# Will this change to a Trainium2 kernel pass its check?

The kernel runs 3 model parts in a row (aimv2, helium, llama1b) on the 8 cores of one Trainium2 chip. It is written with Tile and Bass and kept as a source tree under src/, which a build step joins into one file. The check builds it, runs it in the instruction-level simulator with the race detector on, and compares the outputs with a reference. The source before the change passes.

## The change

~~~diff
--- a/src/aimv2/plan.py
+++ b/src/aimv2/plan.py
@@ -39,7 +39,7 @@
     Buffer("a.y_rows", (KD * P,), BF16, "a.rows", END, TILES),
 ]
 IN, QK, V = (0, 1, 2, 5), (3, 4, 6, 7), (0, 1)
-SCORE, PT, MIX = (2, 5), (6, 7), (3, 4)
+SCORE, PT, MIX = (2, 5), (6, 7), (3, 1)
 OUT, SUMS = (0,), (2,)
 GATE, UP, HIDT, DOWN = (3, 5), (4,), (0,), (0, 1)
 FOLD, ROWS = (2,), (0, 1)
--- a/src/order.py
+++ b/src/order.py
@@ -9,11 +9,11 @@
     ("a.query_key", 1, 3, "act"), ("a.query_key", 0, 2, "act"),
     ("a.scores", 1), ("a.values", 0, "act"), ("a.scores", 2), ("a.values", 1, "dve"), ("a.query_key", 0, 3, "dve"), ("a.values", 2, "act"), ("a.norm", 1), ("a.values", 3, "dve"), ("a.turn_p", 1, "dve"),
     ("a.scores", 3), ("a.norm", 2), ("a.mix", 1), ("a.turn_p", 2, "act"), ("a.norm", 3), ("a.mix", 2), ("a.turn_p", 3, "dve"), ("g.turn",), ("a.mix", 3), ("a.gains", "a.w_g", 0), ("a.scores", 0), ("a.gains", "a.w_g", 1),
-    ("a.project", 1), ("a.gains", "a.w_u", 0), ("a.project", 2), ("a.gains", "a.w_u", 1), ("a.project", 3), ("load", 3), ("a.norm", 0), ("a.turn_p", 0, "act"), ("a.mix", 0), ("load", 6), ("h.diagonals",), ("consts.more", "select"), ("consts.more", "swap"), ("consts.more", "causal"),
-    ("a.squares_x1", 1), ("a.gate", 1), ("a.root_x1", 1), ("a.up", 1), ("a.activate", 1), ("a.squares_x1", 2), ("a.gate", 2), ("a.finish", 1), ("a.turn_hid", 1), ("a.root_x1", 2), ("a.down", 1), ("load", 3), ("a.up", 2), ("a.activate", 2), ("a.squares_x1", 3), ("a.gate", 3), ("a.finish", 2), ("a.turn_hid", 2), ("a.root_x1", 3), ("a.down", 2), ("core",), ("load", 2), ("a.fold", 1), ("a.project", 0), ("load", 1), ("a.up", 3), ("a.activate", 3),
-    ("h.fold", 0, "act"), ("h.fold", 1, "act"), ("a.finish", 3), ("h.fold", 2, "dve"), ("a.turn_hid", 3), ("h.fold", 3, "act"), ("a.down", 3), ("load", 1), ("h.fold", 4, "act"), ("h.first.tables",), ("h.fold", 5, "dve"), ("h.fold", 6, "act"), ("a.fold", 2), ("load", 2), ("h.fold", 7, "dve"),
-    ("h.squares", 0), ("h.first.query_key",), ("h.first.values",), ("h.root", 0), ("h.first.swap",), ("a.squares_x1", 0), ("a.gate", 0), ("h.first.scale",), ("h.first.rotate",), ("h.first.attend",), ("a.root_x1", 0), ("h.first.mix",), ("load", 2), ("h.multiply", 0), ("h.scale", 0), ("a.activate", 0), ("h.rotate", 0), ("a.fold", 3), ("load", 2), ("h.squares", 1), ("h.multiply", 1), ("h.turn", 0), ("h.root", 1), ("h.scale", 1), ("h.rotate", 1), ("h.scores", 0, 0), ("h.scores", 0, 1), ("h.first.collect",), ("load", 4), ("a.up", 0), ("h.turn", 1), ("h.norm", 0, 0), ("h.norm", 0, 1), ("h.turn_p", 0, 0, "act"), ("h.turn_p", 0, 1, "dve"), ("h.scores", 1, 0), ("h.scores", 1, 1), ("a.finish", 0), ("h.mix", 0), ("h.send_mix", 0), ("load", 4), ("h.squares", 2), ("h.multiply", 2), ("h.root", 2), ("a.turn_hid", 0),
+    ("a.project", 1), ("a.gains", "a.w_u", 0), ("warm", 2, 6), ("a.project", 2), ("a.gains", "a.w_u", 1), ("warm", 2, 6), ("a.project", 3), ("load", 9), ("warm", 3, 6), ("h.diagonals",), ("consts.more", "select"), ("consts.more", "swap"), ("consts.more", "causal"),
+    ("a.squares_x1", 1), ("a.gate", 1), ("a.up", 1), ("a.root_x1", 1), ("a.activate", 1), ("a.squares_x1", 2), ("a.gate", 2), ("a.finish", 1), ("a.turn_hid", 1), ("a.root_x1", 2), ("a.down", 1), ("load", 3), ("a.norm", 0), ("a.up", 2), ("a.turn_p", 0, "act"), ("a.activate", 2), ("a.squares_x1", 3), ("a.mix", 0), ("a.gate", 3), ("a.finish", 2), ("a.turn_hid", 2), ("a.root_x1", 3), ("core",), ("a.fold", 1), ("load", 4), ("a.down", 2), ("a.up", 3), ("a.activate", 3),
+    ("h.fold", 0, "act"), ("h.fold", 1, "act"), ("a.finish", 3), ("h.fold", 2, "dve"), ("a.turn_hid", 3), ("h.fold", 3, "act"), ("h.fold", 4, "act"), ("a.down", 3), ("h.first.tables",), ("h.fold", 5, "dve"), ("h.fold", 6, "act"), ("h.fold", 7, "dve"), ("a.fold", 2), ("load", 3),
+    ("h.squares", 0), ("h.first.query_key",), ("h.first.values",), ("h.root", 0), ("h.first.swap",), ("a.project", 0), ("h.first.scale",), ("h.first.rotate",), ("h.first.attend",), ("h.first.mix",), ("h.multiply", 0), ("h.scale", 0), ("h.rotate", 0), ("a.fold", 3), ("load", 3), ("h.squares", 1), ("h.multiply", 1), ("h.first.collect",), ("h.turn", 0), ("h.root", 1), ("h.scale", 1), ("h.scores", 0, 0), ("h.scores", 0, 1), ("h.rotate", 1), ("a.squares_x1", 0), ("a.gate", 0), ("a.root_x1", 0), ("h.norm", 0, 0), ("h.norm", 0, 1), ("h.turn", 1), ("h.turn_p", 0, 0, "act"), ("h.turn_p", 0, 1, "dve"), ("a.activate", 0), ("h.scores", 1, 0), ("h.scores", 1, 1), ("h.mix", 0), ("h.send_mix", 0), ("load", 6), ("a.up", 0), ("h.squares", 2),
     ("consts.more", "turn64"), ("consts.more", "lower"), ("consts.more", "upper"), ("l.clear",), ("consts.more", "pick"),
-    ("l.gather",), ("h.scale", 2), ("l.turn_keys", 0, "act"), ("h.norm", 1, 0), ("h.norm", 1, 1), ("l.root",), ("l.multiply",), ("h.turn_p", 1, 0, "act"), ("h.turn_p", 1, 1, "act"), ("a.down", 0), ("l.scale",), ("h.rotate", 2), ("h.mix", 1), ("h.send_mix", 1), ("load", 4), ("l.rotate",), ("l.turn_keys", 1, "dve"), ("h.turn", 2), ("l.spread",), ("l.turn_keys", 2, "act"), ("l.turn_keys", 3, "dve"), ("h.scores", 2, 0), ("h.scores", 2, 1), ("l.turn_keys", 4, "act"), ("l.turn_keys", 5, "dve"), ("h.norm", 2, 0), ("h.norm", 2, 1), ("l.turn_keys", 6, "act"), ("l.turn_keys", 7, "dve"), ("h.turn_p", 2, 0, "act"), ("h.turn_p", 2, 1, "act"), ("l.score",), ("h.mix", 2), ("h.send_mix", 2), ("l.softmax",), ("h.project", 0), ("h.send", 0), ("l.turn",), ("l.own",), ("l.mix",), ("l.project",), ("a.fold", 0), ("h.project", 1), ("h.send", 1), ("a.rows", 1, "act"), ("a.rows", 2, "act"), ("h.project", 2), ("h.send", 2), ("a.rows", 3, "act"), ("h.write", 0), ("l.add_up",), ("h.write", 1), ("a.rows", 0, "dve"), ("h.write", 2),
+    ("l.gather",), ("a.finish", 0), ("h.norm", 1, 0), ("h.norm", 1, 1), ("l.root",), ("l.multiply",), ("a.turn_hid", 0), ("h.turn_p", 1, 0, "act"), ("h.turn_p", 1, 1, "act"), ("l.scale",), ("h.multiply", 2), ("h.root", 2), ("l.rotate",), ("h.scale", 2), ("h.mix", 1), ("h.send_mix", 1), ("load", 6), ("l.turn_keys", 0, "act"), ("l.spread",), ("h.rotate", 2), ("a.down", 0), ("l.turn_keys", 1, "dve"), ("l.turn_keys", 2, "act"), ("h.turn", 2), ("l.turn_keys", 3, "dve"), ("l.turn_keys", 4, "act"), ("h.scores", 2, 0), ("h.scores", 2, 1), ("l.turn_keys", 5, "dve"), ("l.turn_keys", 6, "act"), ("l.turn_keys", 7, "dve"), ("l.score",), ("h.norm", 2, 0), ("h.norm", 2, 1), ("l.softmax",), ("h.turn_p", 2, 0, "act"), ("h.turn_p", 2, 1, "act"), ("h.project", 0), ("h.send", 0), ("l.turn",), ("l.own",), ("l.mix",), ("h.mix", 2), ("h.send_mix", 2), ("l.project",), ("a.fold", 0), ("h.project", 1), ("h.send", 1), ("a.rows", 1, "act"), ("a.rows", 2, "act"), ("h.project", 2), ("h.send", 2), ("a.rows", 3, "act"), ("h.write", 0), ("l.add_up",), ("h.write", 1), ("a.rows", 0, "dve"), ("h.write", 2),
 ]
 
~~~

## Review

The change moves MIX from banks (3, 4) to (3, 1) in plan.py and reorders order.py, with new "warm" steps. What does src/order.py hold before the change?

~~~text
$ cat -n src/order.py | sed -n '1,60p'
1	ORDER = [
2	    ("consts.first",), ("columns.first",), ("load", 12, False), ("columns",),
3	    ("zero", 0, "act"), ("zero", 1, "dve"), ("zero", 2, "dve"), ("zero", 3, "dve"), ("open",), ("warm", 11, 7), ("g.cast",),
4	    ("a.squares", 0), ("a.squares", 1), ("a.squares", 2), ("a.squares", 3), ("a.root", 0), ("warm", 4, 7),
5	    ("a.scale", 0), ("a.root", 1), ("a.turn", 0, 0, "dve"), ("a.scale", 1), ("warm", 2, 7), ("a.root", 2), ("a.turn", 0, 1, "dve"),
6	    ("a.scale", 2), ("a.turn", 1, 1, "act"), ("a.root", 3), ("a.turn", 1, 0, "dve"), ("a.residual",), ("warm", 1, 7),
7	    ("a.scale", 3), ("a.query_key", 1, 0, "dve"), ("a.turn", 2, 1, "act"), ("a.turn", 2, 0, "dve"), ("a.query_key", 1, 1, "dve"),
8	    ("a.turn", 3, 1, "act"), ("a.turn", 3, 0, "dve"), ("a.query_key", 0, 1, "dve"), ("a.query_key", 0, 0, "dve"), ("a.query_key", 1, 2, "act"),
9	    ("a.query_key", 1, 3, "act"), ("a.query_key", 0, 2, "act"),
10	    ("a.scores", 1), ("a.values", 0, "act"), ("a.scores", 2), ("a.values", 1, "dve"), ("a.query_key", 0, 3, "dve"), ("a.values", 2, "act"), ("a.norm", 1), ("a.values", 3, "dve"), ("a.turn_p", 1, "dve"),
11	    ("a.scores", 3), ("a.norm", 2), ("a.mix", 1), ("a.turn_p", 2, "act"), ("a.norm", 3), ("a.mix", 2), ("a.turn_p", 3, "dve"), ("g.turn",), ("a.mix", 3), ("a.gains", "a.w_g", 0), ("a.scores", 0), ("a.gains", "a.w_g", 1),
12	    ("a.project", 1), ("a.gains", "a.w_u", 0), ("a.project", 2), ("a.gains", "a.w_u", 1), ("a.project", 3), ("load", 3), ("a.norm", 0), ("a.turn_p", 0, "act"), ("a.mix", 0), ("load", 6), ("h.diagonals",), ("consts.more", "select"), ("consts.more", "swap"), ("consts.more", "causal"),
13	    ("a.squares_x1", 1), ("a.gate", 1), ("a.root_x1", 1), ("a.up", 1), ("a.activate", 1), ("a.squares_x1", 2), ("a.gate", 2), ("a.finish", 1), ("a.turn_hid", 1), ("a.root_x1", 2), ("a.down", 1), ("load", 3), ("a.up", 2), ("a.activate", 2), ("a.squares_x1", 3), ("a.gate", 3), ("a.finish", 2), ("a.turn_hid", 2), ("a.root_x1", 3), ("a.down", 2), ("core",), ("load", 2), ("a.fold", 1), ("a.project", 0), ("load", 1), ("a.up", 3), ("a.activate", 3),
14	    ("h.fold", 0, "act"), ("h.fold", 1, "act"), ("a.finish", 3), ("h.fold", 2, "dve"), ("a.turn_hid", 3), ("h.fold", 3, "act"), ("a.down", 3), ("load", 1), ("h.fold", 4, "act"), ("h.first.tables",), ("h.fold", 5, "dve"), ("h.fold", 6, "act"), ("a.fold", 2), ("load", 2), ("h.fold", 7, "dve"),
15	    ("h.squares", 0), ("h.first.query_key",), ("h.first.values",), ("h.root", 0), ("h.first.swap",), ("a.squares_x1", 0), ("a.gate", 0), ("h.first.scale",), ("h.first.rotate",), ("h.first.attend",), ("a.root_x1", 0), ("h.first.mix",), ("load", 2), ("h.multiply", 0), ("h.scale", 0), ("a.activate", 0), ("h.rotate", 0), ("a.fold", 3), ("load", 2), ("h.squares", 1), ("h.multiply", 1), ("h.turn", 0), ("h.root", 1), ("h.scale", 1), ("h.rotate", 1), ("h.scores", 0, 0), ("h.scores", 0, 1), ("h.first.collect",), ("load", 4), ("a.up", 0), ("h.turn", 1), ("h.norm", 0, 0), ("h.norm", 0, 1), ("h.turn_p", 0, 0, "act"), ("h.turn_p", 0, 1, "dve"), ("h.scores", 1, 0), ("h.scores", 1, 1), ("a.finish", 0), ("h.mix", 0), ("h.send_mix", 0), ("load", 4), ("h.squares", 2), ("h.multiply", 2), ("h.root", 2), ("a.turn_hid", 0),
16	    ("consts.more", "turn64"), ("consts.more", "lower"), ("consts.more", "upper"), ("l.clear",), ("consts.more", "pick"),
17	    ("l.gather",), ("h.scale", 2), ("l.turn_keys", 0, "act"), ("h.norm", 1, 0), ("h.norm", 1, 1), ("l.root",), ("l.multiply",), ("h.turn_p", 1, 0, "act"), ("h.turn_p", 1, 1, "act"), ("a.down", 0), ("l.scale",), ("h.rotate", 2), ("h.mix", 1), ("h.send_mix", 1), ("load", 4), ("l.rotate",), ("l.turn_keys", 1, "dve"), ("h.turn", 2), ("l.spread",), ("l.turn_keys", 2, "act"), ("l.turn_keys", 3, "dve"), ("h.scores", 2, 0), ("h.scores", 2, 1), ("l.turn_keys", 4, "act"), ("l.turn_keys", 5, "dve"), ("h.norm", 2, 0), ("h.norm", 2, 1), ("l.turn_keys", 6, "act"), ("l.turn_keys", 7, "dve"), ("h.turn_p", 2, 0, "act"), ("h.turn_p", 2, 1, "act"), ("l.score",), ("h.mix", 2), ("h.send_mix", 2), ("l.softmax",), ("h.project", 0), ("h.send", 0), ("l.turn",), ("l.own",), ("l.mix",), ("l.project",), ("a.fold", 0), ("h.project", 1), ("h.send", 1), ("a.rows", 1, "act"), ("a.rows", 2, "act"), ("h.project", 2), 
18	]
~~~

Which files does src hold?

~~~text
$ wc -l src/*
    1 src/NAME
   26 src/aimv2/attend.py
   18 src/aimv2/config.py
   56 src/aimv2/ffn.py
   11 src/aimv2/fold.py
   24 src/aimv2/loads.py
   23 src/aimv2/norm_in.py
   14 src/aimv2/outproj.py
   11 src/aimv2/output.py
   45 src/aimv2/plan.py
   19 src/aimv2/qkv.py
  206 src/build.py
   19 src/chunks.py
   77 src/common/arena.py
   36 src/common/columns.py
   51 src/common/consts.py
   13 src/common/dims.py
   56 src/common/exchange.py
   17 src/common/kit.py
    4 src/common/matmul.py
   28 src/common/norm.py
    9 src/common/order.py
   38 src/common/pipeline.py
   10 src/common/rope.py
    9 src/common/softmax.py
   21 src/common/stream.py
   12 src/common/transpose.py
    8 src/common/warm.py
   30 src/helium/attend.py
   17 src/helium/config.py
   72 src/helium/first.py
   21 src/helium/fold.py
   17 src/helium/loads.py
   19 src/helium/outproj.py
   51 src/helium/plan.py
   31 src/helium/qkv.py
   12 src/llama1b/cache.py
   18 src/llama1b/config.py
   17 src/llama1b/loads.py
   26 src/llama1b/mix.py
   28 src/llama1b/outproj.py
   44 src/llama1b/plan.py
   42 src/llama1b/qkv.py
   45 src/llama1b/scores.py
   25 src/main.py
   18 src/order.py
   17 src/received.py
    7 src/schedule.py
  111 src/steps.py
 1530 total
~~~

src/order.py is one list of step tuples; it showed no consumer. Which code consumes ("load", n) and ("warm", n, m)?

~~~text
$ cat -n src/steps.py | sed -n '1,80p'
1	from src import received
2	from src.aimv2 import attend as a_attend
3	from src.aimv2 import ffn as a_ffn
4	from src.aimv2 import fold as a_fold
5	from src.aimv2 import loads as a_loads
6	from src.aimv2 import norm_in as a_in
7	from src.aimv2 import outproj as a_out
8	from src.aimv2 import output as a_output
9	from src.aimv2 import qkv as a_qkv
10	from src.aimv2.plan import IN
11	from src.common import columns, warm
12	from src.helium import attend as h_attend
13	from src.helium import first as h_first
14	from src.helium import fold as h_fold
15	from src.helium import loads as h_loads
16	from src.helium import outproj as h_out
17	from src.helium import qkv as h_qkv
18	from src.llama1b import cache as l_cache
19	from src.llama1b import loads as l_loads
20	from src.llama1b import mix as l_mix
21	from src.llama1b import outproj as l_out
22	from src.llama1b import qkv as l_qkv
23	from src.llama1b import scores as l_scores
24	LOADS = [
25	    a_loads.tokens,
26	    a_loads.projections,
27	    a_loads.output,
28	    a_loads.hidden,
29	    h_loads.projections,
30	    h_loads.output,
31	    l_loads.projections,
32	    l_loads.keys,
33	    l_loads.values,
34	    l_loads.output,
35	]
36	STEPS = {
37	    "load": lambda kit, *args: kit.stream.load(*args),
38	    "columns.first": columns.load_first,
39	    "columns": columns.load,
40	    "zero": received.zero,
41	    "open": received.open_all,
42	    "core": lambda kit: setattr(kit, "core", kit.nc.sync.partition_id()),
43	    "warm": warm.warm,
44	    "consts.first": lambda kit: kit.const.first(),
45	    "consts.more": lambda kit, name: kit.const.more(name),
46	    "g.cast": columns.cast,
47	    "g.turn": lambda kit: columns.turn(kit, IN),
48	    "a.residual": a_loads.residual,
49	    "a.squares": a_in.squares,
50	    "a.root": a_in.root,
51	    "a.scale": a_in.scale,
52	    "a.turn": a_in.turn,
53	    "a.query_key": a_qkv.query_key,
54	    "a.values": a_qkv.values,
55	    "a.scores": a_attend.scores,
56	    "a.norm": a_attend.norm,
57	    "a.turn_p": a_attend.turn_p,
58	    "a.mix": a_attend.mix,
59	    "a.project": a_out.project,
60	    "a.gains": a_ffn.gains,
61	    "a.squares_x1": a_ffn.squares,
62	    "a.root_x1": a_ffn.root,
63	    "a.gate": a_ffn.gate,
64	    "a.up": a_ffn.up,
65	    "a.activate": a_ffn.activate,
66	    "a.finish": a_ffn.finish,
67	    "a.turn_hid": a_ffn.turn_hid,
68	    "a.down": a_ffn.down,
69	    "a.fold": a_fold.fold,
70	    "a.rows": a_output.write,
71	    "h.first.tables": h_first.tables,
72	    "h.first.query_key": h_first.query_key,
73	    "h.first.values": h_first.values,
74	    "h.first.swap": h_first.swap,
75	    "h.first.scale": h_first.scale,
76	    "h.first.rotate": h_first.rotate,
77	    "h.first.attend": h_first.attend,
78	    "h.first.mix": h_first.mix,
79	    "h.first.collect": h_first.collect,
80	    "h.diagonals": h_fold.diagonals,
~~~

Steps are named here: load goes to kit.stream.load and warm to warm.warm. How does the arena place a buffer and guard its reuse?

~~~text
$ cat -n src/common/arena.py | sed -n '1,77p'
1	from typing import NamedTuple
2	from src.common.dims import BANK, P, PSUM, SIZE
3	LIMIT = 190 * 1024
4	START, END = "start", "end"
5	class Buffer(NamedTuple):
6	    name: str
7	    shape: tuple
8	    dtype: object
9	    born: str
10	    dies: str
11	    count: int = 1
12	    rows: int = P
13	    shared: bool = False
14	    @property
15	    def bytes(self):
16	        n = SIZE[self.dtype]
17	        for d in self.shape:
18	            n *= d
19	        return -(-n // 32) * 32
20	    def life(self, index, order):
21	        def places(steps):
22	            if steps in (START, END):
23	                return [-1 if steps == START else len(order)]
24	            if steps.startswith("load:"):
25	                return loading(*map(int, steps.split(":")[1:]), order)
26	            every = self.count == 1 or self.shared
27	            mine = [i for i, s in enumerate(order) if s[0] in steps.split() and (every or s[1] == index)]
28	            assert mine, f"{self.name}: no step {steps} {index}"
29	            return mine
30	        return min(places(self.born)), max(places(self.dies))
31	def loading(first, end, order):
32	    places, done = [], 0
33	    for i, step in enumerate(order):
34	        if step[0] == "load":
35	            if done < end and done + step[1] > first:
36	                places.append(i)
37	            done += step[1]
38	    return places
39	def lay_out(buffers, order):
40	    placed, offsets = [], {}
41	    todo = [(b, i, *b.life(i, order)) for b in buffers for i in range(b.count)]
42	    todo.sort(key=lambda x: (x[2] - x[3], -x[0].bytes))
43	    for b, i, lo, hi in todo:
44	        assert lo <= hi, (b.name, i)
45	        start = 0
46	        for s, e in sorted((s, e) for s, e, l, h in placed if l <= hi and lo <= h):
47	            if start + b.bytes <= s:
48	                break
49	            start = max(start, e)
50	        placed.append((start, start + b.bytes, lo, hi))
51	        offsets[b.name, i] = start
52	    return offsets, max(e for _, e, _, _ in placed)
53	class Arena:
54	    def __init__(self, tc, stack, buffers, order):
55	        names = [b.name for b in buffers]
56	        assert len(set(names)) == len(names), "two buffers share a name"
57	        self.buffers = {b.name: b for b in buffers}
58	        self.offsets, top = lay_out(buffers, order)
59	        assert top <= LIMIT, f"the plan needs {top} bytes of SBUF"
60	        self.sbuf = stack.enter_context(tc.tile_pool(name="arena", bufs=1))
61	        self.psum = stack.enter_context(tc.tile_pool(name="banks", bufs=1, space=PSUM))
62	        self.tiles, self.turn = {}, {}
63	    def __call__(self, name, index=0):
64	        if (name, index) not in self.tiles:
65	            b = self.buffers[name]
66	            assert index < b.count, (name, index)
67	            label = name.replace(".", "_") + f"_{index}"
68	            self.tiles[name, index] = self.sbuf.tile([b.rows, *b.shape], b.dtype, name=label, offset=self.offsets[name, index])
69	        return self.tiles[name, index]
70	    def all_of(self, name):
71	        return [self(name, i) for i in range(self.buffers[name].count)]
72	    def tile_of(self, view):
73	        return next(t for t in self.tiles.values() if t[:].tensor.name == view.tensor.name)
74	    def bank(self, ring, shape, dtype):
75	        turn = self.turn[ring] = self.turn.get(ring, -1) + 1
76	        index = ring[turn % len(ring)]
77	        return self.psum.tile(list(shape), dtype, name=f"bank{index}", offset=index * BANK)
~~~

The chunks file turns names into load numbers. What do src/chunks.py lines hold?

~~~text
$ grep -rnE '.*' src/chunks.py
1:CHUNKS = (
2:    ("a.tokens", 4),
3:    ("a.projections", 3),
4:    ("a.output", 1),
5:    ("a.hidden", 7),
6:    ("h.projections", 9),
7:    ("h.output", 4),
8:    ("l.projections", 6),
9:    ("l.keys", 4),
10:    ("l.values", 4),
11:    ("l.output", 4),
12:)
13:def loads(name):
14:    at = 0
15:    for other, n in CHUNKS:
16:        if other == name:
17:            return f"load:{at}:{at + n}"
18:        at += n
19:    raise KeyError(name)
~~~

The aimv2 ffn stages are among those moved. Which banks and tiles do they use?

~~~text
$ cat -n src/aimv2/ffn.py | sed -n '1,56p'
1	from functools import partial
2	from src.aimv2.config import D, EPS, HC, KD, KH, ROOT, rows_of
3	from src.aimv2.plan import DOWN, GATE, HIDT, SUMS, UP
4	from src.common.dims import ACT, ALU, BF16, F32, P, cols
5	from src.common.exchange import SCATTER
6	from src.common.matmul import accumulate
7	from src.common.pipeline import Job
8	from src.common.norm import root_of_slots, squares_of_slots
9	from src.common.transpose import copy_out
10	def gains(kit, name, half):
11	    w, g, n = kit.arena(name, half), kit.arena("g.aimv2_g_m")[:, 0, :], KD // 2
12	    for k in range(n):
13	        kit.nc.vector.tensor_scalar(w[:, k, :], w[:, k, :], g[:, half * n + k : half * n + k + 1], None, ALU.mult)
14	def squares(kit, t):
15	    squares_of_slots(kit, kit.arena("a.sq", t), kit.arena("a.x1_all", t))
16	def root(kit, t):
17	    root_of_slots(kit, kit.arena("a.rms", t)[:, 0:1], kit.arena("a.sq", t)[:], SUMS, D, EPS)
18	def multiply(kit, t, weight, ring):
19	    arena = kit.arena
20	    x, n, bank = arena("a.x1_all", t), KD // 2, arena.bank(ring, [P, HC], F32)
21	    accumulate(kit, bank[:], [(x[:, k, :], arena(weight, k // n)[:, k % n, :]) for k in range(KD)])
22	    return bank
23	def gate(kit, t):
24	    kit.notes["gate", t] = multiply(kit, t, "a.w_g", GATE)
25	def up(kit, t):
26	    kit.notes["up", t] = multiply(kit, t, "a.w_u", UP)
27	def activate(kit, t):
28	    arena, nc, rms = kit.arena, kit.nc, kit.arena("a.rms", t)
29	    half, square, g = rms[:, 1:2], rms[:, 2:3], kit.notes["gate", t]
30	    nc.vector.tensor_scalar(half, rms[:, 0:1], ROOT / 2, None, ALU.mult)
31	    nc.vector.tensor_scalar(square, half, half, 2.0, ALU.mult, ALU.mult)
32	    tanh, lin = arena("a.tanh", t), arena("a.gate", t)
33	    nc.scalar.activation(tanh[:], g[:], ACT.Tanh, scale=half)
34	    nc.vector.scalar_tensor_tensor(lin[:], tanh[:], 1.0, g[:], ALU.add, ALU.mult)
35	def finish(kit, t):
36	    square, u = kit.arena("a.rms", t)[:, 2:3], kit.notes["up", t]
37	    kit.nc.vector.scalar_tensor_tensor(kit.arena("a.hid", t)[:], kit.arena("a.gate", t)[:], square, u[:], ALU.mult, ALU.mult)
38	def turn_hid(kit, t):
39	    hid, hidT = kit.arena("a.hid", t), kit.arena("a.hidT", t)
40	    bank = kit.arena.bank(HIDT, [P, KH, P], BF16)
41	    for f in range(KH):
42	        n = rows_of(f)
43	        kit.nc.tensor.transpose(bank[:n, f, :], hid[:, f * P : f * P + n], kit.const.eye[:])
44	    full = HC // P
45	    copy_out(kit, hidT[:, :full, :], bank[:, :full, :], "dve")
46	    copy_out(kit, hidT[: rows_of(full), full, :], bank[: rows_of(full), full, :], "act")
47	def down(kit, t):
48	    arena, jobs = kit.arena, []
49	    hidT, part = arena("a.hidT", t), arena("a.part", t)
50	    for half, engine in enumerate(("dve", "act")):
51	        bank, out = arena.bank(DOWN, [P, D // 2], F32), part[:, half * 4 : half * 4 + 4, :]
52	        pairs = [(hidT[: rows_of(f), f, :], arena("a.w_d", f)[: rows_of(f), cols(half, D // 2)]) for f in range(KH)]
53	        full = bank[:].rearrange("p (r c) -> p r c", c=P)
54	        jobs.append(Job(bank, bank[:], pairs).to(engine, partial(copy_out, kit, out, full, engine), part))
55	    kit.last_message = kit.pipelines.run("down", jobs)
56	    kit.exchange.send(arena("a.part_all", t)[:], part[:], SCATTER)
~~~

The attend stages use MIX, whose banks changed. What does src/aimv2/attend.py do with SCORE, PT and MIX?

~~~text
$ grep -rnE '.*' src/aimv2/attend.py
1:from src.aimv2.config import T, TILES
2:from src.aimv2.plan import MIX, PT, SCORE
3:from src.common.dims import BF16, F32, P, cols
4:from src.common.exchange import SPREAD
5:from src.common.matmul import accumulate
6:from src.common.softmax import exponents, normalise
7:from src.common.transpose import copy_out, flip
8:def scores(kit, t):
9:    arena = kit.arena
10:    bank = arena.bank(SCORE, [P, T], F32)
11:    accumulate(kit, bank[:], [(arena("a.qT")[:, cols(t)], arena("a.kT")[:])])
12:    exponents(kit, arena("a.p", t)[:], bank[:], arena("a.soft", t))
13:def norm(kit, t):
14:    normalise(kit, kit.arena("a.p", t)[:], kit.arena("a.soft", t))
15:def turn_p(kit, t, engine):
16:    p = kit.arena("a.p", t)
17:    bank = kit.arena.bank(PT, [P, TILES, P], BF16)
18:    flip(kit, bank, [p[:, cols(j)] for j in range(TILES)])
19:    copy_out(kit, kit.arena("a.pT", t)[:], bank[:], engine)
20:def mix(kit, t):
21:    arena = kit.arena
22:    pT, v, out = arena("a.pT", t), arena("a.v"), arena("a.mix", t)
23:    bank = arena.bank(MIX, [P, P], F32)
24:    accumulate(kit, bank[:], [(v[:, j, :], pT[:, j, :]) for j in range(TILES)])
25:    kit.last_message = copy_out(kit, out[:], bank[:], "act")
26:    kit.exchange.send(arena("a.mix_all", t)[:], out[:], SPREAD)
~~~

Banks asked through notes stay in use: GATE from a.gate to a.activate, UP from a.up to a.finish. Mix 0 now asks bank 1. Which banks do the helium steps use?

~~~text
$ cat -n src/helium/plan.py | sed -n '1,51p'
1	from src.chunks import loads
2	from src.common.arena import END, START, Buffer
3	from src.common.dims import BF16, CORES, F32, P
4	from src.helium.config import E, FEW, HEADS, KD, KO, LEAD, QKV, TILES
5	RECEIVED = [
6	    Buffer("h.mix_all", (CORES, HEADS, P), BF16, START, "h.project", TILES),
7	    Buffer("f.few_all", (CORES, HEADS * FEW), BF16, START, "h.first.collect"),
8	    Buffer("h.y_all", (2, CORES, P), BF16, START, END, TILES),
9	]
10	AT_HOME = ("h.y_all",)
11	BUFFERS = RECEIVED + [
12	    Buffer("h.q_raw", (2, KD // 4, HEADS * E), BF16, loads("h.projections"), "h.fold", 4, shared=True),
13	    Buffer("h.k_raw", (2, KD // 2, E), BF16, loads("h.projections"), "h.fold", 2, shared=True),
14	    Buffer("h.v_raw", (2, KD // 2, E), BF16, loads("h.projections"), "h.fold", 2, shared=True),
15	    Buffer("h.w", (KD, QKV), BF16, "h.fold", "h.multiply"),
16	    Buffer("h.diagonal", (2, KD, P), BF16, "h.diagonals", "h.fold"),
17	    Buffer("h.w_o", (KO // 4, 2, P), BF16, loads("h.output"), "h.project h.first.collect", 4, shared=True),
18	    Buffer("h.angles", (2, TILES, E // 2), BF16, START, "h.rotate"),
19	    Buffer("h.sq", (KD, P), BF16, "h.squares", "h.root", TILES),
20	    Buffer("h.rms", (2,), F32, "h.root", "h.scale h.first.scale", TILES, shared=True),
21	    Buffer("h.qkv", (QKV,), BF16, "h.scale", "h.mix", TILES, shared=True),
22	    Buffer("h.prod", (4, HEADS + 1, E // 2), BF16, "h.rotate", "h.rotate", TILES),
23	    Buffer("h.qk", (HEADS + 1, E), BF16, "h.rotate", "h.turn", TILES),
24	    Buffer("h.qT", (HEADS, P), BF16, "h.turn", "h.scores", TILES),
25	    Buffer("h.kT", (TILES, P), BF16, "h.turn", "h.scores"),
26	    Buffer("h.soft", (HEADS, 4), F32, "h.scores", "h.norm", TILES),
27	    Buffer("h.p", (HEADS, TILES * P), BF16, "h.scores", "h.turn_p", TILES),
28	    Buffer("h.pT", (HEADS, TILES, P), BF16, "h.turn_p", "h.mix", TILES),
29	    Buffer("h.mix", (HEADS, P), BF16, "h.send_mix", END, TILES),
30	    Buffer("h.y", (2, P), BF16, "h.project", END, TILES),
31	]
32	BUFFERS += [
33	    Buffer("f.angles", (2, E), BF16, "h.first.tables", "h.first.tables", rows=LEAD),
34	    Buffer("f.tables", (2, HEADS * FEW + LEAD), F32, "h.first.tables", "h.first.swap"),
35	    Buffer("f.qk", (HEADS * FEW + LEAD,), BF16, "h.first.query_key", "h.first.swap"),
36	    Buffer("f.prod", (2, HEADS * FEW + LEAD), F32, "h.first.swap", "h.first.rotate"),
37	    Buffer("f.v", (E,), BF16, "h.first.scale", "h.first.mix", rows=LEAD),
38	    Buffer("f.rotated", (HEADS * FEW + LEAD,), BF16, "h.first.rotate", "h.first.attend"),
39	    Buffer("f.diagonal", (HEADS * FEW + LEAD,), F32, "h.first.scale", "h.first.scale", rows=LEAD),
40	    Buffer("f.scale", (HEADS * FEW + LEAD,), F32, "h.first.scale", "h.first.rotate"),
41	    Buffer("f.soft", (3,), F32, "h.first.attend", "h.first.attend", rows=HEADS * FEW),
42	    Buffer("f.few", (LEAD,), BF16, "h.first.attend", "h.first.attend", rows=HEADS * FEW),
43	    Buffer("f.fewT", (HEADS * FEW,), BF16, "h.first.attend", "h.first.mix", rows=LEAD),
44	    Buffer("f.inv", (HEADS * FEW,), F32, "h.first.mix", "h.first.mix"),
45	    Buffer("f.mix", (HEADS * FEW,), BF16, "h.first.mix", END),
46	    Buffer("f.out", (2, FEW), BF16, "h.first.collect", END),
47	]
48	QKV_RING, TURN, SUMS = (3, 4), (5,), (2,)
49	SCORE, PT, MIX = (0, 1), (2, 5), (2,)
50	OUT, FOLD = (3, 2), (6, 7)
51	F_QK, F_V, F_SWAP, F_SCALE, F_SCORE, F_MIX, F_OUT, F_TABLES = (7,), (1,), (6,), (7,), (6,), (7,), (6,), (2,)
~~~

The qkv steps of helium moved around a.gate 0. Where do they use their banks?

~~~text
$ cat -n src/helium/qkv.py | sed -n '1,31p'
1	from src.common.dims import ACT, ALU, BF16, F32, P
2	from src.common.matmul import accumulate
3	from src.common.norm import root_of_slots, squares_of_slots
4	from src.common.rope import rotate
5	from src.common.transpose import copy_out, flip, scaled_copy
6	from src.helium.config import E, EPS, HEADS, KD, QKV, ROOT, SCALE, Y, source
7	from src.helium.plan import QKV_RING, SUMS, TURN
8	def squares(kit, i):
9	    squares_of_slots(kit, kit.arena("h.sq", i), kit.arena("a.y_all", source(i)))
10	def root(kit, i):
11	    rms = kit.arena("h.rms", i)
12	    root_of_slots(kit, rms[:, 0:1], kit.arena("h.sq", i)[:], SUMS, Y, EPS)
13	    kit.nc.gpsimd.tensor_scalar(rms[:, 1:2], rms[:, 0:1], ROOT, None, ALU.mult)
14	def multiply(kit, i):
15	    y, w = kit.arena("a.y_all", source(i)), kit.arena("h.w")
16	    bank = kit.notes["qkv", i] = kit.arena.bank(QKV_RING, [P, QKV], F32)
17	    return accumulate(kit, bank[:], [(y[:, k, :], w[:, k, :]) for k in range(KD)])
18	def scale(kit, i):
19	    kit.nc.scalar.activation(kit.arena("h.qkv", i)[:], kit.notes["qkv", i][:], ACT.Copy, scale=kit.arena("h.rms", i)[:, 1:2])
20	def rotate_heads(kit, i):
21	    arena, n = kit.arena, HEADS + 1
22	    qkv, prod, qk = arena("h.qkv", i), arena("h.prod", i), arena("h.qk", i)
23	    halves = lambda ap: [ap.rearrange("p (h two e) -> p h two e", h=n, two=2)[:, :, c] for c in range(2)]
24	    cos, sin = (arena("h.angles")[:, c, i : i + 1, :].to_broadcast([P, n, E // 2]) for c in range(2))
25	    rotate(kit, halves(qk[:].rearrange("p h e -> p (h e)")), halves(qkv[:, : n * E]), cos, sin, [prod[:, c] for c in range(4)])
26	def turn(kit, i):
27	    arena, n = kit.arena, HEADS + 1
28	    qk, out = arena("h.qk", i), arena.bank(TURN, [P, n, P], BF16)
29	    flip(kit, out, [qk[:, h, :] for h in range(n)])
30	    scaled_copy(kit, arena("h.qT", i)[:], out[:, :HEADS, :], SCALE, "act")
31	    copy_out(kit, arena("h.kT")[:, i, :], out[:, HEADS, :], "dve")
~~~

Bank 5 is a hazard: the fourth GATE turn puts a.gate 0 there, and the new order runs h.turn 1 (TURN is bank 5) before a.activate 0 reads it. Other hazards are SBUF size and message order. What do the docs of placement by offset say of a tile used after its bytes are taken?

~~~text
$ grep -rnE '[^|]{0,400}offset=N|slot.{0,80}(wait|releas)|last use|out of order alloc|Deadlock detected|same (bytes|offset)' docs
(library or docs, not printed)
~~~

The grep pointed to docs/trainium-docs/programming-models/02-tile.md, line 48 on (tile offsets) and line 206 (written orders that can run). In which direction does Tile add waits between overlapping tiles when the older one is read after the newer is written?

~~~text
$ cat -n docs/trainium-docs/programming-models/02-tile.md | sed -n '44,66p'
(library or docs, not printed)
~~~

Engine order decides whether the wait is a cycle. In which order does src/schedule.py run the steps, and on which engine do the flip and copy_out helpers in src/common/transpose.py write?

~~~text
$ grep -rnE 'in_written_order|def run|STEPS\[|def flip|def copy_out|def scaled_copy|def accumulate|transpose\(|scalar\.copy|tensor_copy' src
src/aimv2/ffn.py:43:        kit.nc.tensor.transpose(bank[:n, f, :], hid[:, f * P : f * P + n], kit.const.eye[:])
src/schedule.py:1:from src.common.order import in_written_order
src/schedule.py:3:def run(kit, order):
src/schedule.py:4:    with in_written_order(kit.tc):
src/schedule.py:6:            STEPS[name](kit, *args)
src/common/transpose.py:2:def flip(kit, bank, blocks, rows=P):
src/common/transpose.py:4:        kit.last_matmul = kit.nc.tensor.transpose(bank[: block.free_size(), i, :rows], block, kit.const.eye[:rows, :rows])
src/common/transpose.py:5:def copy_out(kit, out, in_, engine):
src/common/transpose.py:7:        return kit.nc.scalar.copy(out, in_)
src/common/transpose.py:8:    return kit.nc.vector.tensor_copy(out, in_)
src/common/transpose.py:9:def scaled_copy(kit, out, in_, factor, engine):
src/common/order.py:4:def in_written_order(tc):
src/common/columns.py:28:            kit.nc.vector.tensor_copy(kit.arena(f"g.{name}")[:], kit.arena(f"g.{name}.bf16")[:])
src/common/columns.py:31:    kit.nc.tensor.transpose(bank[:], kit.arena("g.rows")[:], kit.const.eye[:TOTAL, :TOTAL])
src/common/columns.py:32:    kit.nc.vector.tensor_copy(kit.arena("g.columns")[:], bank[:])
src/common/matmul.py:1:def accumulate(kit, out, pairs, first=True, last=True):
src/common/pipeline.py:14:    def run(self, name, jobs):
src/llama1b/scores.py:38:    nc.vector.tensor_copy(shift[upper], shift[lower])
src/llama1b/scores.py:43:    nc.vector.tensor_copy(inv[upper], inv[lower])
src/helium/first.py:13:    kit.nc.vector.tensor_copy(both[:].rearrange("t c (two e) -> t c two e", two=2), angles)
src/helium/first.py:53:    nc.vector.transpose(arena("f.fewT")[:], p[:])
~~~

The docs showed that, for tiles placed by offset, Tile holds back the first write to a tile until the tiles written before it on those bytes are used for the last time, and grep showed schedule.py line 4 keeping the written order. ACT therefore has the h.turn 1 copy ahead of the a.activate 0 read.

## Verdict

1. The change sets MIX to banks (3, 1) and reorders the steps. a.gate 0 now stands after h.rotate 1, and h.norm 0, h.turn 1 and two h.turn_p steps precede a.activate 0.
2. GATE is (3, 5) (plan.py line 44); arena.py lines 75-76 give turns 3, 5, 3, 5 to gates 1, 2, 3, 0, so gate 0 is in bank 5. ffn.py lines 33-34 read it in a.activate 0. Before, a.activate 0 stood ahead of h.turn 0.
3. TURN is (5,) (helium/plan.py line 48). h.turn 1 transposes into bank 5 (qkv.py lines 28-29), then copies on ACT (line 30). The first write waits for the last use of gate 0, the DVE operation at ffn.py line 34, which needs the tanh of line 33 on ACT. The written order (schedule.py line 4) puts the ACT copy ahead of that tanh, and the copy needs the transposes. This is a cycle.
4. MIX: turns 3, 1, 3, 1 put a.mix 0 in bank 1, while up 2 holds bank 4 (ffn.py line 20, UP). No clash there.
5. Loads: the new counts 12+9+3+4+3+3+6+6 make 46, the sum of chunks.py lines 2-11.
6. Open: the SBUF sum under the new lifetimes (arena.py line 59) and the remote message order were not worked through. The first would stop the build before the cycle; it is weighed as less likely, since most lifetimes move little. The cycle weighs most: deadlock.

Forecast: deadlock.

## The check

~~~text
tile_stack_aimv2_helium_llama1b.py: 47 modules, 1372 lines
E   concourse.bass_interp.DeadlockException: Deadlock detected!
E   Tile bank5_1375 (needed by I-1376, InstMatmult from src/common/transpose.py:4) is waiting for a slot of tag 'offset=10240 bytes=2048 bufs=1 align_bytes=32' of pool 'banks' (bufs=1); all of that tag's slots are held by bank5_1350.
E   If the tiles on a line above must be live at the same time, raise bufs= for their tag or give some of them another tag.
E   If tiles on the same bytes must be live at the same time, give one of them other bytes, for example with offset= or a larger ring window.
Core 0 deadlocked waiting for tile slot bank5_1375 (space=PSUM, bytes=262144, tag=Some("offset=10240 bytes=2048 bufs=1 align_bytes=32_banks_98")) in I-1376
(cores stuck: [0]; every core's waits and its program are in check.log)
1 failed
~~~

## Finding the cause

The build stopped on bank5_1375 at I-1376, waiting for bank5_1350, so a tile in bank 5 is still held; which steps made these two tiles is inferred from the order. Does check.log name other instructions that hold bank5_1350 or wait ahead of its release?

~~~text
$ grep -rnE 'bank5_1350|bank5_1375|I-1376\b|ffn\.py:3[34]|qkv\.py:(29|30)' check.log
2:Core 0, ins I-1377, InstMatmult from src/common/transpose.py:4 deadlocked waiting for instruction I-1376, InstMatmult from src/common/transpose.py:4 to start in instruction I-1377
4:Core 0, ins I-1378, InstMatmult from src/common/transpose.py:4 deadlocked waiting for instruction I-1376, InstMatmult from src/common/transpose.py:4 to start in instruction I-1378
5:Core 0, ins I-1380, InstActivation from src/common/transpose.py:11 deadlocked waiting for instruction I-1376, InstMatmult from src/common/transpose.py:4 to complete in instruction I-1380
8:Core 0, ins I-1381, InstTensorCopy from src/common/transpose.py:8 deadlocked waiting for instruction I-1376, InstMatmult from src/common/transpose.py:4 to complete in instruction I-1381
15:Core 0, ins I-1387, InstMatmult from src/common/transpose.py:4 deadlocked waiting for instruction I-1376, InstMatmult from src/common/transpose.py:4 to start in instruction I-1387
18:Core 0, ins I-1388, InstTensorCopy from src/common/transpose.py:8 deadlocked waiting for instruction I-1376, InstMatmult from src/common/transpose.py:4 to start in instruction I-1388
22:Core 0, ins I-1393, InstActivation from src/aimv2/ffn.py:33 deadlocked waiting for instruction I-1389, InstTensorScalarPtr from src/aimv2/ffn.py:30 to complete in instruction I-1393
23:Core 0, ins I-1393, InstActivation from src/aimv2/ffn.py:33 deadlocked waiting for instruction I-1385, InstTensorCopy from src/common/transpose.py:7 to start in instruction I-1393
24:Core 0, ins I-1394, InstTensorScalarPtr from src/aimv2/ffn.py:34 deadlocked waiting for instruction I-1393, InstActivation from src/aimv2/ffn.py:33 to complete in instruction I-1394
25:Core 0, ins I-1394, InstTensorScalarPtr from src/aimv2/ffn.py:34 deadlocked waiting for instruction I-1390, InstTensorScalarPtr from src/aimv2/ffn.py:31 to start in instruction I-1394
32:Core 0, ins I-1400, InstTensorReduce from src/common/softmax.py:4 deadlocked waiting for instruction I-1394, InstTensorScalarPtr from src/aimv2/ffn.py:34 to start in instruction I-1400
35:Core 0, ins I-1401, InstActivation from src/common/softmax.py:5 deadlocked waiting for instruction I-1393, InstActivation from src/aimv2/ffn.py:33 to start in instruction I-1401
102:Core 0, ins I-3436, InstRemoteWaitInc from src/common/stream.py:15 deadlocked waiting for instruction I-1393, InstActivation from src/aimv2/ffn.py:33 to start in instruction I-3436
116:Core 0, ins I-3441, InstRemoteWaitInc from src/common/stream.py:15 deadlocked waiting for instruction I-1393, InstActivation from src/aimv2/ffn.py:33 to start in instruction I-3441
170:Core 0, ins I-1486, InstTensorScalarPtr from src/aimv2/ffn.py:37 deadlocked waiting for instruction I-1394, InstTensorScalarPtr from src/aimv2/ffn.py:34 to complete in instruction I-1486
472:Core 0, ins I-1589, InstTensorCopy from src/common/transpose.py:7 deadlocked waiting for instruction I-1394, InstTensorScalarPtr from src/aimv2/ffn.py:34 to start in instruction I-1589
[cut]
~~~

Where exactly do a.gate 0, h.turn 1 and a.activate 0 stand in the changed line of src/order.py?

~~~text
$ cat -n src/order.py | sed -n '15,15p'
15	    ("h.squares", 0), ("h.first.query_key",), ("h.first.values",), ("h.root", 0), ("h.first.swap",), ("a.project", 0), ("h.first.scale",), ("h.first.rotate",), ("h.first.attend",), ("h.first.mix",), ("h.multiply", 0), ("h.scale", 0), ("h.rotate", 0), ("a.fold", 3), ("load", 3), ("h.squares", 1), ("h.multiply", 1), ("h.first.collect",), ("h.turn", 0), ("h.root", 1), ("h.scale", 1), ("h.scores", 0, 0), ("h.scores", 0, 1), ("h.rotate", 1), ("a.squares_x1", 0), ("a.gate", 0), ("a.root_x1", 0), ("h.norm", 0, 0), ("h.norm", 0, 1), ("h.turn", 1), ("h.turn_p", 0, 0, "act"), ("h.turn_p", 0, 1, "dve"), ("a.activate", 0), ("h.scores", 1, 0), ("h.scores", 1, 1), ("h.mix", 0), ("h.send_mix", 0), ("load", 6), ("a.up", 0), ("h.squares", 2),
~~~

A moved a.activate 0 must not open a further clash. Which lines of the llama files pass a bank on through notes, and in which ring?

~~~text
$ grep -rnE 'bank\(|notes|^def ' src/llama1b
src/llama1b/mix.py:6:def turn(kit):
src/llama1b/mix.py:7:    p, bank = kit.arena("l.p"), kit.arena.bank(PT, [P, KEYS // 2, 2 * ROWS], BF16)
src/llama1b/mix.py:10:def own_values(kit):
src/llama1b/mix.py:12:    bank = arena.bank(NEW, [E, ROWS], F32)
src/llama1b/mix.py:16:def values(kit):
src/llama1b/mix.py:19:    out, both = arena.bank(MIX, [P, B, 2, HEADS], F32), arena("l.halves")
src/llama1b/outproj.py:6:def project(kit):
src/llama1b/outproj.py:9:    bank = arena.bank(OUT, [P, KD, B], F32)
src/llama1b/outproj.py:15:def add_up(kit):
src/llama1b/outproj.py:18:    bank, half = arena.bank(SUM, [P, KD, B], F32), KD // 2
src/llama1b/outproj.py:25:        rows = arena.bank(Y, [B, half, P], BF16)
src/llama1b/cache.py:5:def turn_keys(kit, pair, engine):
src/llama1b/cache.py:10:    bank = arena.bank(CACHE, [P, KEYS, P], BF16)
src/llama1b/scores.py:6:def clear(kit):
src/llama1b/scores.py:8:def spread(kit):
src/llama1b/scores.py:11:    bank = arena.bank(SPREAD, [P, HEADS + 1, B], F32)
src/llama1b/scores.py:21:def score(kit):
src/llama1b/scores.py:25:    old, new = arena.bank(SCORE, [2 * ROWS, PAST // 2], F32), arena.bank(NEW, [ROWS, 1], F32)
src/llama1b/scores.py:28:    kit.notes["scores"] = old, new
src/llama1b/scores.py:29:def softmax(kit):
src/llama1b/scores.py:30:    arena, nc, (old, new) = kit.arena, kit.nc, kit.notes["scores"]
src/llama1b/loads.py:4:def keys(kit):
src/llama1b/loads.py:6:def values(kit):
src/llama1b/loads.py:8:def cache(kit, buffer, name):
src/llama1b/loads.py:12:def projections(kit):
src/llama1b/loads.py:15:def output(kit):
src/llama1b/qkv.py:10:def gather(kit):
src/llama1b/qkv.py:18:def root(kit):
src/llama1b/qkv.py:23:def multiply(kit):
src/llama1b/qkv.py:26:    bank = kit.notes["l.qkv"] = arena.bank(QKV, [P, PARTS, B], F32)
src/llama1b/qkv.py:31:def scale(kit):
src/llama1b/qkv.py:35:    kit.nc.vector.tensor_tensor(arena("l.qkv")[:], kit.notes["l.qkv"][:], scale, ALU.mult)
src/llama1b/qkv.py:36:def rotate(kit):
src/llama1b/qkv.py:39:    bank = arena.bank(TURN, [P, PARTS, B], F32)
~~~

The log shows the cycle: I-1376 waits for the slot held by bank5_1350, whose readers I-1393 and I-1394 at ffn.py lines 33-34 stand after copies. The llama grep showed that score passes two banks, of rings SCORE and NEW, to softmax through notes. Does a.activate 0 ahead of h.turn 1 free bank 5 in time?

The message names bank5_1375, needed by matmul I-1376 (transpose.py line 4), waiting for the slot of bank5_1350 at offset 10240, bank 5. By order and rings these are h.turn 1 (TURN (5,)) and a.gate 0, the fourth turn of GATE (3, 5). The last readers of the gate bank are I-1393 and I-1394 (ffn.py lines 33 and 34, a.activate 0), which check.log shows held behind earlier instructions: I-1393 waits for the ACT copy I-1385 of h.turn_p to start, I-1394 for DVE work. The written order puts the h.turn 1 scaled copy I-1380 ahead of them, and that waits for I-1376. The changed line 15 of src/order.py, which places h.turn 1 and both h.turn_p steps between a.gate 0 and a.activate 0, set the cycle off.

~~~diff
--- a/src/order.py
+++ b/src/order.py
@@ -12,7 +12,7 @@
     ("a.project", 1), ("a.gains", "a.w_u", 0), ("warm", 2, 6), ("a.project", 2), ("a.gains", "a.w_u", 1), ("warm", 2, 6), ("a.project", 3), ("load", 9), ("warm", 3, 6), ("h.diagonals",), ("consts.more", "select"), ("consts.more", "swap"), ("consts.more", "causal"),
     ("a.squares_x1", 1), ("a.gate", 1), ("a.up", 1), ("a.root_x1", 1), ("a.activate", 1), ("a.squares_x1", 2), ("a.gate", 2), ("a.finish", 1), ("a.turn_hid", 1), ("a.root_x1", 2), ("a.down", 1), ("load", 3), ("a.norm", 0), ("a.up", 2), ("a.turn_p", 0, "act"), ("a.activate", 2), ("a.squares_x1", 3), ("a.mix", 0), ("a.gate", 3), ("a.finish", 2), ("a.turn_hid", 2), ("a.root_x1", 3), ("core",), ("a.fold", 1), ("load", 4), ("a.down", 2), ("a.up", 3), ("a.activate", 3),
     ("h.fold", 0, "act"), ("h.fold", 1, "act"), ("a.finish", 3), ("h.fold", 2, "dve"), ("a.turn_hid", 3), ("h.fold", 3, "act"), ("h.fold", 4, "act"), ("a.down", 3), ("h.first.tables",), ("h.fold", 5, "dve"), ("h.fold", 6, "act"), ("h.fold", 7, "dve"), ("a.fold", 2), ("load", 3),
-    ("h.squares", 0), ("h.first.query_key",), ("h.first.values",), ("h.root", 0), ("h.first.swap",), ("a.project", 0), ("h.first.scale",), ("h.first.rotate",), ("h.first.attend",), ("h.first.mix",), ("h.multiply", 0), ("h.scale", 0), ("h.rotate", 0), ("a.fold", 3), ("load", 3), ("h.squares", 1), ("h.multiply", 1), ("h.first.collect",), ("h.turn", 0), ("h.root", 1), ("h.scale", 1), ("h.scores", 0, 0), ("h.scores", 0, 1), ("h.rotate", 1), ("a.squares_x1", 0), ("a.gate", 0), ("a.root_x1", 0), ("h.norm", 0, 0), ("h.norm", 0, 1), ("h.turn", 1), ("h.turn_p", 0, 0, "act"), ("h.turn_p", 0, 1, "dve"), ("a.activate", 0), ("h.scores", 1, 0), ("h.scores", 1, 1), ("h.mix", 0), ("h.send_mix", 0), ("load", 6), ("a.up", 0), ("h.squares", 2),
+    ("h.squares", 0), ("h.first.query_key",), ("h.first.values",), ("h.root", 0), ("h.first.swap",), ("a.project", 0), ("h.first.scale",), ("h.first.rotate",), ("h.first.attend",), ("h.first.mix",), ("h.multiply", 0), ("h.scale", 0), ("h.rotate", 0), ("a.fold", 3), ("load", 3), ("h.squares", 1), ("h.multiply", 1), ("h.first.collect",), ("h.turn", 0), ("h.root", 1), ("h.scale", 1), ("h.scores", 0, 0), ("h.scores", 0, 1), ("h.rotate", 1), ("a.squares_x1", 0), ("a.gate", 0), ("a.root_x1", 0), ("h.norm", 0, 0), ("h.norm", 0, 1), ("a.activate", 0), ("h.turn", 1), ("h.turn_p", 0, 0, "act"), ("h.turn_p", 0, 1, "dve"), ("h.scores", 1, 0), ("h.scores", 1, 1), ("h.mix", 0), ("h.send_mix", 0), ("load", 6), ("a.up", 0), ("h.squares", 2),
     ("consts.more", "turn64"), ("consts.more", "lower"), ("consts.more", "upper"), ("l.clear",), ("consts.more", "pick"),
     ("l.gather",), ("a.finish", 0), ("h.norm", 1, 0), ("h.norm", 1, 1), ("l.root",), ("l.multiply",), ("a.turn_hid", 0), ("h.turn_p", 1, 0, "act"), ("h.turn_p", 1, 1, "act"), ("l.scale",), ("h.multiply", 2), ("h.root", 2), ("l.rotate",), ("h.scale", 2), ("h.mix", 1), ("h.send_mix", 1), ("load", 6), ("l.turn_keys", 0, "act"), ("l.spread",), ("h.rotate", 2), ("a.down", 0), ("l.turn_keys", 1, "dve"), ("l.turn_keys", 2, "act"), ("h.turn", 2), ("l.turn_keys", 3, "dve"), ("l.turn_keys", 4, "act"), ("h.scores", 2, 0), ("h.scores", 2, 1), ("l.turn_keys", 5, "dve"), ("l.turn_keys", 6, "act"), ("l.turn_keys", 7, "dve"), ("l.score",), ("h.norm", 2, 0), ("h.norm", 2, 1), ("l.softmax",), ("h.turn_p", 2, 0, "act"), ("h.turn_p", 2, 1, "act"), ("h.project", 0), ("h.send", 0), ("l.turn",), ("l.own",), ("l.mix",), ("h.mix", 2), ("h.send_mix", 2), ("l.project",), ("a.fold", 0), ("h.project", 1), ("h.send", 1), ("a.rows", 1, "act"), ("a.rows", 2, "act"), ("h.project", 2), ("h.send", 2), ("a.rows", 3, "act"), ("h.write", 0), ("l.add_up",), ("h.write", 1), ("a.rows", 0, "dve"), ("h.write", 2),
 ]
~~~

The build should find no cycle on bank 5, because the gate 0 readers now stand ahead of h.turn 1 on ACT and DVE. The kernel likely passes; the stream semaphores and message order were not worked through, so a failure there remains possible.

~~~text
tile_stack_aimv2_helium_llama1b.py: 47 modules, 1372 lines
Relative error of output 0 in the simulator: 4.051e-03
Relative error of output 1 in the simulator: 6.469e-03
Relative error of output 2 in the simulator: 7.904e-03
1 passed
~~~

## Why

In the changed src/order.py, h.turn 1 stood between a.gate 0 and a.activate 0. Both use bank 5: gate 0 as the fourth turn of GATE (3, 5), h.turn 1 through TURN (5,). Tile's scheduler stopped the build: bank5_1375, needed by transpose I-1376, waited for the slot held by bank5_1350. The ACT copy I-1380 waited for I-1376. Behind it in the written order, ACT copy I-1385 had to start before tanh I-1393, and I-1394, the last reader of the gate bank, waited for I-1393. Moving only a.activate 0, ahead of h.turn 1 and the two h.turn_p steps, made the kernel pass, with MIX (3, 1) kept.

In these runs the build deadlocked with h.turn 1 between a.gate 0 and a.activate 0, and passed with a.activate 0 ahead of h.turn 1.

Read before the verdict: src/order.py:1-60, src/steps.py:1-80, src/common/arena.py:1-77, src/aimv2/ffn.py:1-56, src/helium/plan.py:1-51, src/helium/qkv.py:1-31, docs/trainium-docs/programming-models/02-tile.md:44-66.
